# Will this change to a Trainium2 kernel pass its check?

The kernel runs 3 model parts in a row (bertb, ebf, cerebras) on the 8 cores of one Trainium2 chip. It is written with Tile and Bass and kept as a source tree under src/, which a build step joins into one file. The check builds it, runs it in the instruction-level simulator with the race detector on, and compares the outputs with a reference. The source before the change passes.

## The change

~~~diff
--- a/src/bertb/load.py
+++ b/src/bertb/load.py
@@ -10,8 +10,13 @@
 def projections(p):
     for name in ("k", "q", "v"):
         w, src = p.new("bertb.w" + name), p.ins["bertb_w_" + name][:, :].rearrange("(c k) n -> k c n", k=PARTS)
-        p.sp.dma_start(out=w[:, :, 0:64], in_=src[:, :, bass.ds(p.pid * 64, 64)])
-        p.sp.dma_start(out=w[:, :, 64:128], in_=src[:, :, bass.ds(p.pair * 64 + 512, 64)])
+        p.queue.dma_start(out=w[:, :, 0:64], in_=src[:, :, bass.ds(p.pid * 64, 64)])
+        p.queue.dma_start(out=w[:, :, 64:128], in_=src[:, :, bass.ds(p.pair * 64 + 512, 64)])
+def output_projection(p):
+    wo, src = p.new("bertb.wo"), p.ins["bertb_w_o"]
+    p.sp.dma_start(out=wo[0:64, :, :], in_=src[0:512, :].rearrange("(r d) n -> d r n", d=64))
+    for odd in range(2):
+        p.sp.dma_start(out=wo[64:128, odd::2, :], in_=src[512:768, :].rearrange("(r d) n -> d r n", d=64))
 def residuals(p):
     for part, lo in ((MAIN, SPLIT), (HEAD, 0)):
         p.sp.dma_start(out=p.new("bertb.x_" + part.name)[:], in_=p.ins["bertb_x"][bass.ds(p.pid * part.rows + lo, part.rows), :])
--- a/src/bertb/mix.py
+++ b/src/bertb/mix.py
@@ -5,12 +5,12 @@
     return exchange.Round(p, [p.new("bertb.mixT_" + part.name)[:] for part in (MAIN, HEAD)]).open()
 def send(p, r, part):
     r.all_to_all(p.get("bertb.stage_" + part.name)[:], "R p (S t) -> S p R t", t=part.rows)
-def project(p, bank, stream, part, wide):
+def project(p, bank, part, wide):
     name, n, mixT = part.name, part.rows, p.get("bertb.mixT_" + part.name)
     ps = wide.next([1024], parts=n)
     terms = [(p.get("ident")[:n, :n], p.get("bertb.x_" + name)[:]), bank.term(p, "b_o", n)]
-    wo = [stream.take(f"bertb.wo{i}") for i in range(2)]
-    rows(p, ps, terms + [(mixT[:, r, :], wo[r // 4][:, r % 4, :]) for r in range(8)], D)
+    wo = p.get("bertb.wo")
+    rows(p, ps, terms + [(mixT[:, r, :], wo[:, r, :]) for r in range(8)], D)
     return ps
 def normal(p, part, ps):
     norm.normal_rows(p, p.new("bertb.z_" + part.name), ps, part.rows)
--- a/src/bertb/plan.py
+++ b/src/bertb/plan.py
@@ -25,17 +25,9 @@
     for name in ("b_o", "b_down", "g_m", "b_m"):
         bank.add(name, "bertb_" + name, 0, D)
     return bank
-def wo_source(half):
-    def source(p):
-        src, r0 = p.ins["bertb_w_o"], 4 * half
-        out = [((slice(0, 64), slice(None), slice(None)), src[r0 * 64 : (r0 + 4) * 64, :].rearrange("(r d) n -> d r n", d=64))]
-        shared = src[512 + r0 * 32 : 512 + r0 * 32 + 128, :].rearrange("(r d) n -> d r n", d=64)
-        return out + [((slice(64, 128), slice(odd, 4, 2), slice(None)), shared) for odd in range(2)]
-    return source
 def loads():
-    out = [Load(f"bertb.wo{i}", [4, D], wo_source(i)) for i in range(2)]
-    out += [Load("bertb.up", [KC * FF], packed_source("bertb_w_up", 4), slots=4)]
-    return out + [Load(f"bertb.down{i}", [KC, D], rows_source("bertb_w_down", i * KC, KC)) for i in range(4)]
+    up = Load("bertb.up", [KC * FF], packed_source("bertb_w_up", 4), slots=4)
+    return [up] + [Load(f"bertb.down{i}", [KC, D], rows_source("bertb_w_down", i * KC, KC)) for i in range(4)]
 def bufs():
     b = []
     def add(key, free, first, last, dtype=BF16, **kw):
@@ -46,6 +38,7 @@
         add(name, [KC, 128], "b.load", "b.qkv")
     for name in ("qT", "kA", "kB"):
         add(name, [TOKENS], "b.load", "b.attn")
+    add("wo", [8, D], "b.load", "b.mix")
     add("qB", [TOKENS // 2], "b.qkv", "b.attn")
     add("v", [QT, 128], "b.qkv", "b.attn")
     add("p", [TOKENS], "b.attn", "b.attn", slots=3)
--- a/src/cerebras/attention.py
+++ b/src/cerebras/attention.py
@@ -5,17 +5,24 @@
 def emit(p, cols, ring):
     qT, kT, v, stage = (p.get("cerebras.qT"), p.get("cerebras.kT"), p.get("cerebras.v"), p.new("cerebras.stage"))
     causal, shared = p.get("cerebras.causal"), p.get("cerebras.causal_b")
-    units = [(qT[:, 0, t * PARTS : (t + 1) * PARTS], 0, causal[:, t, :], [(4 * t, None)]) for t in range(QT)]
-    units.append((p.get("cerebras.qB")[:], 1, shared[:], [(0, constants.EVEN), (4, constants.ODD)]))
-    for q, head, mask, places in units:
-        s, probs, pT, scratch, mix = (ring.next([TOKENS]), p.new("cerebras.p"), p.new("cerebras.pT"), p.new("cerebras.s"), p.new("cerebras.mix"))
-        p.pe.matmul(s[:], lhsT=q, rhs=kT[:, head, :], start=True, stop=True)
-        total = exp_rows_biased(p, probs[:], s[:], mask, scratch[:], PARTS, scratch[:])
-        transpose_probs(p, ring, probs, pT[:], PARTS, PARTS, range(QT), "dve")
-        o = ring.next([PARTS])
+    units = [(p.get("cerebras.qB")[:], 1, shared[:], [(0, constants.EVEN), (4, constants.ODD)])]
+    units += [(qT[:, 0, t * PARTS : (t + 1) * PARTS], 0, causal[:, t, :], [(4 * t, None)]) for t in range(QT)]
+    probs, totals, scores = ([], [], [])
+    for q, head, mask, _ in units:
+        scores.append(ring.next([TOKENS]))
+        p.pe.matmul(scores[-1][:], lhsT=q, rhs=kT[:, head, :], start=True, stop=True)
+    for (q, head, mask, _), s in zip(units, scores):
+        probs.append(p.new("cerebras.p"))
+        totals.append(exp_rows_biased(p, probs[-1][:], s[:], mask, PARTS))
+    outs = []
+    for (q, head, mask, _), x in zip(units, probs):
+        pT, o = p.new("cerebras.pT"), ring.next([PARTS])
+        transpose_probs(p, ring, x, pT[:], PARTS, PARTS, range(QT), "dve")
         weighted_rows(p, o[:], lambda i: pT[:, i, :], lambda i: v[:, i, head * 128 : (head + 1) * 128], QT)
+        outs.append(o)
+    for (q, head, mask, places), o, total in zip(units, outs, totals):
+        mix, oT = p.new("cerebras.mix"), ring.next([PARTS], BF16)
         p.dve.tensor_scalar(out=mix[:], in0=o[:], scalar1=inverse(p, total, PARTS), scalar2=None, op0=ALU.mult)
-        oT = ring.next([PARTS], BF16)
         p.pe.transpose(oT[:], mix[:], p.get("ident")[:])
         for at, keep in places:
             put(p, stage[:, at : at + 4, head, :], oT[:].rearrange("p (s t) -> p s t", t=OWN), cols.col(p, f"v{head}"), keep)
--- a/src/cerebras/plan.py
+++ b/src/cerebras/plan.py
@@ -65,7 +65,6 @@
         add(name, [2, TOKENS], "qkv", "attn")
     add("qB", [PARTS], "qkv", "attn")
     add("v", [QT, 256], "qkv", "attn")
-    add("s", [TOKENS], "attn", "attn", F32, slots=3)
     add("p", [TOKENS], "attn", "attn", slots=3)
     add("pT", [QT, PARTS], "attn", "attn", slots=3)
     add("mix", [PARTS], "attn", "attn", slots=3)
--- a/src/common/constants.py
+++ b/src/common/constants.py
@@ -28,7 +28,7 @@
     p.pool.memset(p.new("neg_half")[:], -0.5)
 def load_masks(p):
     table = p.nc.inline_tensor(mask_table(), name="core_masks")
-    p.sp.dma_start(out=p.new("masks")[:], in_=table[bass.ds(p.pid, 1), :, :].rearrange("a p c -> (a p) c"))
+    p.queue.dma_start(out=p.new("masks")[:], in_=table[bass.ds(p.pid, 1), :, :].rearrange("a p c -> (a p) c"))
 def mask(p, column, lo=0, hi=PARTS, n=1):
     return p.get("masks")[lo:hi, column : column + n]
 
--- a/src/common/program.py
+++ b/src/common/program.py
@@ -6,9 +6,9 @@
         self.flip = 0
     def stage(self, name):
         self.arena.now = name
-    def read_index(self):
-        self.pid = self.sp.partition_id()
-        self.pair = self.nc.s_assert_within(self.pid >> 1, 0, 3)
+    def read_index(self, engine):
+        pid = engine.partition_id()
+        self.pid, self.pair, self.queue = pid, self.nc.s_assert_within(pid >> 1, 0, 3), engine
     def evac_engine(self):
         self.flip ^= 1
         return "dve" if self.flip else "act"
--- a/src/common/softmax.py
+++ b/src/common/softmax.py
@@ -1,9 +1,9 @@
 from src.common.types import ALU, AF, BF16, F32, PARTS
-def exp_rows_biased(p, probs, scores, bias, scratch, rows, flat):
+def exp_rows_biased(p, probs, scores, bias, rows):
     top = p.small.tile([PARTS, 1], F32, name="top")
-    p.dve.tensor_tensor_reduce(out=scratch, in0=scores, in1=bias, op0=ALU.add, op1=ALU.min, scale=-1.0, scalar=1e30, accum_out=top[:rows, :])
+    p.dve.tensor_tensor_reduce(out=scores, in0=scores, in1=bias, op0=ALU.add, op1=ALU.min, scale=-1.0, scalar=1e30, accum_out=top[:rows, :])
     total = p.small.tile([PARTS, 1], F32, name="total")
-    p.act.activation(probs, flat, AF.Exp, bias=top[:rows, :], scale=-1.0, accum_out=total[:rows, :])
+    p.act.activation(probs, scores, AF.Exp, bias=top[:rows, :], scale=-1.0, accum_out=total[:rows, :])
     return total[:rows, :]
 def inverse(p, total, rows):
     inv = p.small.tile([PARTS, 1], F32, name="inv")
--- /dev/null
+++ b/src/common/warm.py
@@ -0,0 +1,5 @@
+def warm(p, n, bank):
+    ps, moving = p.arena.banks(bank, [512], name="warm"), p.get("ident")[:].unsqueeze(1).to_broadcast([128, 4, 128])
+    for _ in range(n):
+        p.pe.matmul(ps[:].rearrange("p (a b) -> p a b", a=4), lhsT=p.get("ident")[:], rhs=moving, start=True, stop=True)
+
--- a/src/ebf/attention.py
+++ b/src/ebf/attention.py
@@ -22,10 +22,10 @@
     c, pos = h // 2, stream.take(f"ebf.pos{h // 6}")
     q, k_all = p.get("ebf.qO" if h % 2 else "ebf.qE"), p.get("ebf.k_all")[:].rearrange("p r (c t) -> p r c t", t=OWN)
     halves = lambda x: x.rearrange("p (i t) -> p i t", i=2)
-    s, probs, scratch = ring.next([2, 512], parts=COLS), p.new("ebf.p"), p.new("ebf.s")
+    s, probs = ring.next([2, 512], parts=COLS), p.new("ebf.p")
     for i in range(2):
         p.pe.matmul(s[:, i, :HALF], lhsT=q[:, c, :], rhs=k_all[:, 4 * i : 4 * i + 4, c, :], start=True, stop=True)
-    total = exp_rows_biased(p, probs[:], s[:, :, :HALF], halves(pos[:, h % 6, :]), halves(scratch[:]), COLS, scratch[:])
+    total = exp_rows_biased(p, halves(probs[:]), s[:, :, :HALF], halves(pos[:, h % 6, :]), COLS)
     if h % 6 == 5:
         stream.done(f"ebf.pos{h // 6}")
     return probs, total
--- a/src/ebf/plan.py
+++ b/src/ebf/plan.py
@@ -22,8 +22,8 @@
 def loads():
     out = [Load("ebf." + key, [KC * D], packed_source("ebf_w_" + key[1])) for key in ("wk", "wv", "wq")]
     out += [Load(f"ebf.in{2 - i}", [KC, FF], packed_cols_source("ebf_w_in", (1 - i) * FF, FF), slots=2) for i in range(2)]
-    out += [Load(f"ebf.out{i}", [KC, D], rows_source("ebf_w_out", i * KC, KC)) for i in range(2)]
-    out += [Load(f"ebf.pos{i}", [HEADS // 2, TOKENS], position_source(i), parts=COLS) for i in range(2)]
+    pos = [Load(f"ebf.pos{i}", [HEADS // 2, TOKENS], position_source(i), parts=COLS) for i in range(2)]
+    out += pos[:1] + [Load(f"ebf.out{i}", [KC, D], rows_source("ebf_w_out", i * KC, KC)) for i in range(2)] + pos[1:]
     half = lambda i: Load(f"ebf.merge{i}", [KC, D], rows_source("ebf_w_merge", i * KC, KC))
     out += [half(1), Load("ebf.wo", [KC * D], packed_source("ebf_w_o")), half(0)]
     out += [Load("ebf.mup", [KC * FF], packed_source("ebf_w_mup", 2), slots=2)]
@@ -41,7 +41,7 @@
         return out + [(rows(HALO + OWN, COLS), view(0, HALO)[:, :, bass.ds(before, TOKENS)])]
     return source
 def taps():
-    cols = Columns("taps", "b.load", "b.qkv", "e.attn")
+    cols = Columns("taps", "b.load", "b.mix", "b.ffn")
     cols.add("taps", TAPS * FC, matrix("ebf_taps"))
     cols.add("merge_taps", MERGE_TAPS * FC, matrix("ebf_merge_taps"))
     return cols
@@ -49,19 +49,19 @@
     b = []
     def add(key, free, first, last, dtype=BF16, **kw):
         b.append(Buf("ebf." + key, free, dtype, first, last, **kw))
-    add("diag", [TAPS * FC, 128], "b.attn", "e.attn")
-    add("merge_diag", [MERGE_TAPS * FC, 128], "b.attn", "e.merge")
+    add("diag", [TAPS * FC, 128], "b.ffn", "e.attn")
+    add("merge_diag", [MERGE_TAPS * FC, 128], "b.ffn", "e.merge")
     add("z", [D], "e.front", "e.front", parts=OWN)
     add("ends", [2, KC, HALO], "e.front", "e.front")
-    add("edges", [8, 2 * KC * HALO], "b.ffn", "e.kv")
+    add("edges", [8, 2 * KC * HALO], "e.front", "e.kv")
     add("pick", [2, KC * HALO, 8], "e.kv", "e.kv", F32)
     add("halo", [2, KC * HALO], "e.kv", "e.kv", F32)
     add("hA", [KC, COLS], "e.front", "e.kv")
     add("hG", [KC, COLS], "e.front", "e.gate")
     add("k_own", [KC, OWN], "e.kv", "e.kv")
     add("v_own", [D], "e.kv", "e.kv", parts=OWN)
-    add("k_all", [8, KC * OWN], "b.ffn", "e.attn")
-    add("v_all", [8, D], "b.ffn", "e.attn", parts=OWN)
+    add("k_all", [8, KC * OWN], "e.front", "e.attn")
+    add("v_all", [8, D], "e.front", "e.attn", parts=OWN)
     add("qE", [KC, COLS], "b.attn", "e.attn")
     add("qO", [KC, COLS], "b.attn", "e.attn")
     add("gate", [FC, COLS], "e.gate", "e.attn")
@@ -70,7 +70,6 @@
     add("gated", [FC, NEAR], "e.attn", "e.attn")
     add("pair", [FC, NEAR], "e.attn", "e.merge")
     add("merged", [FC, OWN], "e.attn", "e.merge")
-    add("s", [TOKENS], "e.attn", "e.attn", F32, parts=COLS, slots=2)
     add("p", [TOKENS], "e.attn", "e.attn", parts=COLS, slots=2)
     add("pT", [8, COLS], "e.attn", "e.attn", parts=OWN, slots=2)
     add("mix", [D], "e.attn", "e.merge", parts=COLS)
--- a/src/schedule.py
+++ b/src/schedule.py
@@ -23,6 +23,8 @@
 from src.common.program import Program
 from src.common.stream import Stream
 from src.common.types import BF16
+from src.common.warm import warm
+from src.common.weave import Filler
 from src.common.weave import run as run_all
 from src.common.weave import weave
 from src.ebf import attention as ebf_attention
@@ -68,27 +70,28 @@
             cerebras(p, stream, cols[2], banks[2], narrow, spreads[1])
 def load(p, stream, cols, banks, taps):
     bertb_load.inputs(p)
-    p.read_index()
+    p.read_index(p.act)
     bertb_load.projections(p)
+    cols[0].load(p, p.act)
+    constants.load_masks(p)
     constants.emit(p)
     bertb_qkv.clear(p)
+    warm(p, 8, 5)
+    bertb_load.output_projection(p)
+    stream.start()
+    p.read_index(p.sp)
     taps.load(p, p.pool)
-    cols[0].load(p, p.sp)
-    constants.load_masks(p)
-    stream.start()
-    bertb_load.residuals(p)
     for b in banks:
         b.emit(p, p.pool)
     cols[1].load(p, p.pool)
     cols[2].load(p, p.sp)
+    bertb_load.residuals(p)
 def bertb(p, stream, cols, bank, taps, narrow, wide):
     p.stage("b.qkv")
     bertb_qkv.emit(p, cols[0], narrow)
-    taps.turn(p, 7)
     p.stage("b.attn")
     r, lanes = bertb_mix.open_round(p), Lanes(p, "bertb")
     ebf_front.clear_queries(p)
-    ebf_front.diagonals(p, taps, "ebf.diag", "taps", TAPS * FC, FC)
     for part in PARTS_HERE:
         p.new("bertb.mix_" + part.name)
         p.new("bertb.stage_" + part.name)
@@ -96,34 +99,37 @@
     bertb_mix.send(p, r, MAIN)
     bertb_mix.send(p, r, HEAD)
     r.close()
-    ebf_front.diagonals(p, taps, "ebf.merge_diag", "merge_taps", MERGE_TAPS * FC, FC)
     p.stage("b.mix")
     bertb_qkv.spread_norm_rows(p, bank, narrow)
-    cols[1].turn(p, 3)
-    cols[2].turn(p, 3)
-    bertb_mix.normal(p, MAIN, bertb_mix.project(p, bank, stream, MAIN, wide))
-    rows = bertb_mix.project(p, bank, stream, HEAD, wide)
-    stream.done("bertb.wo0", "bertb.wo1")
+    for c in (taps, cols[1], cols[2]):
+        c.turn(p, 3)
+    bertb_mix.normal(p, MAIN, bertb_mix.project(p, bank, MAIN, wide))
+    rows = bertb_mix.project(p, bank, HEAD, wide)
     bertb_mix.turn(p, cols[0], MAIN, narrow)
     bertb_mix.normal(p, HEAD, rows)
     p.stage("b.ffn")
+    ebf_front.diagonals(p, taps, "ebf.diag", "taps", TAPS * FC, FC)
     run_all(bertb_ffn.up(p, cols[0], stream, MAIN, narrow))
     bertb_mix.turn(p, cols[0], HEAD, narrow)
+    run_all(bertb_ffn.up(p, cols[0], stream, HEAD, narrow))
+    stream.done("bertb.up")
+    stream.hold()
     run_all(bertb_ffn.down_main(p, bank, stream, wide))
+    ebf_front.diagonals(p, taps, "ebf.merge_diag", "merge_taps", MERGE_TAPS * FC, FC)
 def ebf(p, stream, all_cols, banks, narrow, wide, spread):
     cols, bank = all_cols[1], banks[1]
+    p.stage("e.front")
     y0 = [bertb_out.tensor(p, part) for part in PARTS_HERE]
     r = ebf_kv.open_round(p, bertb_out.places(*y0))
     spread.emit(p, p.nc.inline_tensor(cerebras_tables.average(64), name="average64"))
-    p.stage("e.front")
     ebf_front.normal(p)
-    run_all(bertb_ffn.up(p, all_cols[0], stream, HEAD, narrow))
-    stream.done("bertb.up")
-    stream.hold()
-    ebf_front.own(p, r, cols, narrow)
+    head = Filler(bertb_ffn.down_head(p, banks[0], stream, BankRing(p.arena, [2, 3], "h"), spread))
+    head.some(22)
+    few = BankRing(p.arena, [0, 1], "k")
+    ebf_front.own(p, r, cols, few)
     p.stage("e.kv")
-    arrived = ebf_kv.emit(p, r, cols, bank, stream, wide, narrow)
-    run_all(bertb_ffn.down_head(p, banks[0], stream, narrow, spread))
+    arrived = ebf_kv.emit(p, r, cols, bank, stream, wide, few)
+    head.rest()
     stream.done(*(f"bertb.down{i}" for i in range(4)))
     ebf_front.halo(p, cols)
     ebf_gate.queries(p, cols, stream, narrow)
@@ -140,7 +146,6 @@
     cerebras_tables.consts(p)
     ebf_merge.finish(p, cols, stream, BankRing(p.arena, [2, 3, 4, 5], "m"))
     bertb_out.store(p, *y0)
-    stream.hold()
     p.stage("e.mlp")
     ebf_mlp.emit(p, cols, bank, stream, wide, narrow)
 def cerebras(p, stream, cols, bank, narrow, spread):
@@ -148,17 +153,20 @@
     y1_rows = ebf_out.rows(p)
     r = cerebras_front.open_round(p, y1_rows)
     spread.emit(p, p.nc.inline_tensor(cerebras_tables.average(32), name="average32"))
-    stream.resume(cerebras_front.emit(p, r, narrow))
+    cerebras_front.emit(p, r, narrow)
+    warm(p, 20, 7)
     cerebras_front.spread(p, cols)
     p.stage("c.qkv")
+    cerebras_qkv.emit(p, cols, stream, narrow)
     ebf_out.send(p, r)
-    cerebras_qkv.emit(p, cols, stream, narrow)
     cerebras_front.residual(p, y1_rows)
     p.stage("c.attn")
-    cerebras_attention.emit(p, cols, narrow)
+    cerebras_attention.emit(p, cols, BankRing(p.arena, range(8), "c"))
     cerebras_mix.send(p, r)
+    warm(p, 16, 7)
     p.stage("c.mix")
     cerebras_mix.emit(p, r, cols, bank, stream, narrow, spread)
+    warm(p, 16, 7)
     p.stage("c.ffn")
     ebf_out.store(p, y1_rows)
     cerebras_ffn.emit(p, r, cols, stream, BankRing(p.arena, [0, 1], "f"))
~~~

## Review

The change moves output weights and loads, adds warm matmuls and splits down_head around other work. src/common/stream.py is the place of the streamed weights. How do start, take, done, hold and resume order the loads, and which engine issues them?

~~~text
$ cat -n src/common/stream.py | sed -n '1,72p'
1	from src.common import order
2	from src.common.arena import Buf
3	from src.common.types import BF16, PARTS
4	SLOT = 9216
5	SLOTS = 11
6	UNDER_WAY = 3
7	class Load:
8	    def __init__(self, key, shape, source, parts=PARTS, slots=1):
9	        self.key, self.shape, self.source, self.parts, self.slots = key, list(shape), source, parts, slots
10	class Stream:
11	    def __init__(self, p, loads):
12	        self.p, self.loads, self.tiles, self.next, self.held = p, loads, {}, 0, False
13	        self.sems = [p.tc.alloc_semaphore(f"stream{i}") for i in range(UNDER_WAY)]
14	        self.at, self.oldest, self.over = self._positions(), 0, set()
15	    def _positions(self):
16	        out, n = {}, 0
17	        for load in self.loads:
18	            if n % SLOTS + load.slots > SLOTS:
19	                n += SLOTS - n % SLOTS
20	            out[load.key] = n
21	            n += load.slots
22	        assert len(out) == len(self.loads)
23	        return out
24	    @staticmethod
25	    def bufs(first, last):
26	        return [Buf("ring", [SLOT // 2], BF16, first, last, slots=SLOTS, at=0)]
27	    def start(self):
28	        self._fill()
29	    def _fill(self, after=None):
30	        while self.next < len(self.loads):
31	            load = self.loads[self.next]
32	            used = self.at[self.loads[self.oldest].key] if self.oldest < self.next else self.at[load.key]
33	            if self.at[load.key] + load.slots - used > SLOTS:
34	                return
35	            section = self._issue(load)
36	            if after is not None:
37	                order.behind(self.p, section, after.ins)
38	    def _issue(self, load):
39	        p, sem = self.p, self.sems[self.next % len(self.sems)]
40	        self.next += 1
41	        at = p.arena.bufs["ring"].at + self.at[load.key] % SLOTS * SLOT
42	        tile = self.tiles[load.key] = p.arena.sbuf.tile([load.parts, *load.shape], BF16, name=load.key.replace(".", "_"), offset=at)
43	        pieces = load.source(p)
44	        with p.tc.tile_critical(name="load_" + load.key, done={(sem, 16 * len(pieces)): [tile[:]]}) as section:
45	            for part, src in pieces:
46	                p.sp.dma_start(out=tile[part], in_=src).then_inc(sem, 16)
47	        return section
48	    def take(self, key):
49	        assert key in self.tiles, f"{key} is not under way yet"
50	        return self.tiles[key]
51	    def done(self, *keys):
52	        self.over |= set(keys)
53	        while self.oldest < self.next and self.loads[self.oldest].key in self.over:
54	            self.oldest += 1
55	        if not self.held:
56	            self._fill()
57	    def hold(self):
58	        self.held = True
59	    def resume(self, after=None):
60	        self.held = False
61	        self._fill(after)
62	ALL = (slice(None),) * 3
63	def rows_source(name, lo, n):
64	    return lambda p: [(ALL, p.ins[name][lo * PARTS : (lo + n) * PARTS, :].rearrange("(c k) n -> k c n", k=PARTS))]
65	def packed_source(name, pieces=1):
66	    def source(p):
67	        src = p.ins[name][:, :].rearrange("(k c) n -> k (c n)", k=PARTS)
68	        n = src.shape[1] // pieces
69	        return [((slice(None), slice(i * n, (i + 1) * n)), src[:, i * n : (i + 1) * n]) for i in range(pieces)]
70	    return source
71	def packed_cols_source(name, lo, n):
72	    return lambda p: [(ALL, p.ins[name][:, lo : lo + n].rearrange("(k c) n -> k c n", k=PARTS))]
~~~

src/schedule.py is the file that sequences the stages. In which order does the unchanged source run its stages, and how are the rings built?

~~~text
$ cat -n src/schedule.py | sed -n '28,107p'
28	from src.ebf import attention as ebf_attention
29	from src.ebf import front as ebf_front
30	from src.ebf import gate as ebf_gate
31	from src.ebf import kv as ebf_kv
32	from src.ebf import merge as ebf_merge
33	from src.ebf import mlp as ebf_mlp
34	from src.ebf import out as ebf_out
35	from src.ebf import plan as ebf_plan
36	from src.ebf.config import FC, MERGE_TAPS, TAPS
37	STAGES = ["b.load", "b.qkv", "b.attn", "b.mix", "b.ffn", "e.front", "e.kv", "e.gate", "e.attn", "e.merge", "e.mlp"]
38	STAGES += ["c.front", "c.qkv", "c.attn", "c.mix", "c.ffn", "c.out"]
39	ENGINES = {getattr(mybir.EngineType, name) for name in ("PE", "Activation", "DVE", "Pool", "SP")}
40	def hand_over():
41	    return [
42	        Buf("y0.main", [768], BF16, "b.ffn", "e.merge", parts=96),
43	        Buf("y0.head", [384], BF16, "e.kv", "e.merge"),
44	        Buf("y1.own", [768], BF16, "e.mlp", "c.qkv", parts=96),
45	    ]
46	def all_loads():
47	    return bertb_plan.loads() + ebf_plan.loads() + cerebras_plan.loads()
48	def run(tc, ins, outs):
49	    cols = [bertb_plan.columns(), ebf_plan.columns(), cerebras_plan.columns()]
50	    banks = [bertb_plan.row_bank(), ebf_plan.row_bank(), cerebras_plan.row_bank()]
51	    bufs = constants.bufs(STAGES[0], STAGES[-1]) + Stream.bufs(STAGES[0], STAGES[-1]) + hand_over()
52	    bufs += bertb_plan.bufs() + ebf_plan.bufs() + cerebras_plan.bufs()
53	    taps = ebf_plan.taps()
54	    spreads = Blocked("average64", 64, 768, "b.ffn", "e.kv"), Blocked("average32", 32, 1536, "c.front", "c.ffn")
55	    for x in (*cols, *banks, taps, *spreads):
56	        bufs += x.bufs()
57	    arena = Arena(tc, STAGES, bufs)
58	    with tc.sbuf_pool(name="small", bufs=6) as small, tc.sbuf_pool(name="arena", bufs=1) as sbuf, tc.psum_pool(name="banks", bufs=1) as psum:
59	        arena.open(sbuf, psum)
60	        p = Program(tc, ins, outs, arena)
61	        p.small = small
62	        stream = Stream(p, all_loads())
63	        narrow, wide = BankRing(arena, [0, 1, 2, 3], "n"), BankRing(arena, [4, 6], "w")
64	        with tc.manual_schedule(engines=ENGINES):
65	            load(p, stream, cols, banks, taps)
66	            bertb(p, stream, cols, banks[0], taps, narrow, wide)
67	            ebf(p, stream, cols, banks, narrow, wide, spreads[0])
68	            cerebras(p, stream, cols[2], banks[2], narrow, spreads[1])
69	def load(p, stream, cols, banks, taps):
70	    bertb_load.inputs(p)
71	    p.read_index()
72	    bertb_load.projections(p)
73	    constants.emit(p)
74	    bertb_qkv.clear(p)
75	    taps.load(p, p.pool)
76	    cols[0].load(p, p.sp)
77	    constants.load_masks(p)
78	    stream.start()
79	    bertb_load.residuals(p)
80	    for b in banks:
81	        b.emit(p, p.pool)
82	    cols[1].load(p, p.pool)
83	    cols[2].load(p, p.sp)
84	def bertb(p, stream, cols, bank, taps, narrow, wide):
85	    p.stage("b.qkv")
86	    bertb_qkv.emit(p, cols[0], narrow)
87	    taps.turn(p, 7)
88	    p.stage("b.attn")
89	    r, lanes = bertb_mix.open_round(p), Lanes(p, "bertb")
90	    ebf_front.clear_queries(p)
91	    ebf_front.diagonals(p, taps, "ebf.diag", "taps", TAPS * FC, FC)
92	    for part in PARTS_HERE:
93	        p.new("bertb.mix_" + part.name)
94	        p.new("bertb.stage_" + part.name)
95	    bertb_attention.emit(p, cols[0], lanes, bertb_attention.units(MAIN) + bertb_attention.units(HEAD))
96	    bertb_mix.send(p, r, MAIN)
97	    bertb_mix.send(p, r, HEAD)
98	    r.close()
99	    ebf_front.diagonals(p, taps, "ebf.merge_diag", "merge_taps", MERGE_TAPS * FC, FC)
100	    p.stage("b.mix")
101	    bertb_qkv.spread_norm_rows(p, bank, narrow)
102	    cols[1].turn(p, 3)
103	    cols[2].turn(p, 3)
104	    bertb_mix.normal(p, MAIN, bertb_mix.project(p, bank, stream, MAIN, wide))
105	    rows = bertb_mix.project(p, bank, stream, HEAD, wide)
106	    stream.done("bertb.wo0", "bertb.wo1")
107	    bertb_mix.turn(p, cols[0], MAIN, narrow)
~~~

Those lines showed an eleven-slot stream ring issued from p.sp with three semaphores, and a manual schedule. Hazards: the change drops one hold and one resume; if these were not a pair, fills might stop. How do later stages hold and resume before the change?

~~~text
$ cat -n src/schedule.py | sed -n '107,168p'
107	    bertb_mix.turn(p, cols[0], MAIN, narrow)
108	    bertb_mix.normal(p, HEAD, rows)
109	    p.stage("b.ffn")
110	    run_all(bertb_ffn.up(p, cols[0], stream, MAIN, narrow))
111	    bertb_mix.turn(p, cols[0], HEAD, narrow)
112	    run_all(bertb_ffn.down_main(p, bank, stream, wide))
113	def ebf(p, stream, all_cols, banks, narrow, wide, spread):
114	    cols, bank = all_cols[1], banks[1]
115	    y0 = [bertb_out.tensor(p, part) for part in PARTS_HERE]
116	    r = ebf_kv.open_round(p, bertb_out.places(*y0))
117	    spread.emit(p, p.nc.inline_tensor(cerebras_tables.average(64), name="average64"))
118	    p.stage("e.front")
119	    ebf_front.normal(p)
120	    run_all(bertb_ffn.up(p, all_cols[0], stream, HEAD, narrow))
121	    stream.done("bertb.up")
122	    stream.hold()
123	    ebf_front.own(p, r, cols, narrow)
124	    p.stage("e.kv")
125	    arrived = ebf_kv.emit(p, r, cols, bank, stream, wide, narrow)
126	    run_all(bertb_ffn.down_head(p, banks[0], stream, narrow, spread))
127	    stream.done(*(f"bertb.down{i}" for i in range(4)))
128	    ebf_front.halo(p, cols)
129	    ebf_gate.queries(p, cols, stream, narrow)
130	    p.stage("e.gate")
131	    ebf_gate.first(p, cols, bank, stream, wide, narrow)
132	    stream.resume(arrived)
133	    p.stage("e.attn")
134	    pair = BankRing(p.arena, [0, 1], "g")
135	    total = lambda: p.arena.banks(0, [1024], parts=96, name="x3")
136	    weave(ebf_attention.emit(p, stream), chain(ebf_gate.second(p, cols, stream, pair), ebf_merge.start(p, bank, stream, total)), 1.0)
137	    bertb_out.send(p, r)
138	    r.close()
139	    p.stage("e.merge")
140	    cerebras_tables.consts(p)
141	    ebf_merge.finish(p, cols, stream, BankRing(p.arena, [2, 3, 4, 5], "m"))
142	    bertb_out.store(p, *y0)
143	    stream.hold()
144	    p.stage("e.mlp")
145	    ebf_mlp.emit(p, cols, bank, stream, wide, narrow)
146	def cerebras(p, stream, cols, bank, narrow, spread):
147	    p.stage("c.front")
148	    y1_rows = ebf_out.rows(p)
149	    r = cerebras_front.open_round(p, y1_rows)
150	    spread.emit(p, p.nc.inline_tensor(cerebras_tables.average(32), name="average32"))
151	    stream.resume(cerebras_front.emit(p, r, narrow))
152	    cerebras_front.spread(p, cols)
153	    p.stage("c.qkv")
154	    ebf_out.send(p, r)
155	    cerebras_qkv.emit(p, cols, stream, narrow)
156	    cerebras_front.residual(p, y1_rows)
157	    p.stage("c.attn")
158	    cerebras_attention.emit(p, cols, narrow)
159	    cerebras_mix.send(p, r)
160	    p.stage("c.mix")
161	    cerebras_mix.emit(p, r, cols, bank, stream, narrow, spread)
162	    p.stage("c.ffn")
163	    ebf_out.store(p, y1_rows)
164	    cerebras_ffn.emit(p, r, cols, stream, BankRing(p.arena, [0, 1], "f"))
165	    cerebras_ffn.total(p, bank, narrow, spread)
166	    p.stage("c.out")
167	    cerebras_out.emit(p, r)
168	    r.close()
~~~

Every hold has its resume: line 122 pairs with 132, and lines 143 and 151 are both dropped. Which uses of pid, pair, read_index and the engines' DMA starts exist, so that registers match engines?

~~~text
$ grep -rnE 'p\.pid|p\.pair|read_index|dma_start|exp_rows_biased|partition_id' src
src/ebf/plan.py:33:        src, n, pid = p.ins["ebf_pos_bias"][:, :], HEADS // 2, p.pid
src/ebf/attention.py:2:from src.common.softmax import exp_rows_biased, inverse, transpose_probs, weighted_rows
src/ebf/attention.py:28:    total = exp_rows_biased(p, probs[:], s[:, :, :HALF], halves(pos[:, h % 6, :]), halves(scratch[:]), COLS, scratch[:])
src/ebf/out.py:8:    p.sp.dma_start(out=p.outs[1].rearrange("(r q) f -> q r f", q=OWN), in_=rows)
src/schedule.py:71:    p.read_index()
src/common/stream.py:46:                p.sp.dma_start(out=tile[part], in_=src).then_inc(sem, 16)
src/common/rowbank.py:18:            queue.dma_start(out=t[part : part + 1, col : col + n], in_=p.ins[source][lo : lo + n].rearrange("(c f) -> c f", c=1))
src/common/constants.py:31:    p.sp.dma_start(out=p.new("masks")[:], in_=table[bass.ds(p.pid, 1), :, :].rearrange("a p c -> (a p) c"))
src/common/columns.py:34:                last = queue.dma_start(out=dst, in_=src)
src/common/columns.py:37:            last = queue.dma_start(out=raw[:, at : at + chunks], in_=p.ins[name][:].rearrange("(q c) -> q c", q=PARTS))
src/common/blocked.py:10:        p.sp.dma_start(out=p.new(self.key)[:], in_=table[:, :])
src/common/program.py:9:    def read_index(self):
src/common/program.py:10:        self.pid = self.sp.partition_id()
src/common/softmax.py:2:def exp_rows_biased(p, probs, scores, bias, scratch, rows, flat):
src/cerebras/tables.py:14:    p.sp.dma_start(out=raw[:], in_=nc.inline_tensor(pick(), name="pick")[:, :])
src/cerebras/front.py:23:    p.sp.dma_start(out=p.new("cerebras.x")[:], in_=tokens[bass.ds(p.pid * OWN, OWN), :])
src/cerebras/plan.py:12:        return [one(p.pid * PARTS), one(p.pair * PARTS + 1024)]
src/cerebras/plan.py:21:    own = lambda p: [(None, p.ins["cerebras_b_up"][bass.ds(p.pid * FF_OWN, FF_OWN)].rearrange("(c f) -> c f", f=PARTS))]
src/cerebras/plan.py:33:        return [(place(0), view[:, :, bass.ds(p.pid * PARTS, PARTS)]), (place(PARTS), view[:, :, bass.ds(p.pair * PARTS + 1024, PARTS)])]
src/cerebras/plan.py:38:        return [((slice(None),) * 3, view[:, 6 * half : 6 * half + 6, bass.ds(p.pid * FF_OWN, FF_OWN)])]
src/cerebras/plan.py:42:        view = p.ins["cerebras_w_down"][bass.ds(p.pid * FF_OWN, FF_OWN), :].rearrange("(c k) n -> k c n", k=PARTS)
src/cerebras/attention.py:3:from src.common.softmax import exp_rows_biased, inverse, transpose_probs, weighted_rows
src/cerebras/attention.py:13:        total = exp_rows_biased(p, probs[:], s[:], mask, scratch[:], PARTS, scratch[:])
src/cerebras/out.py:7:        p.sp.dma_start(out=out[j], in_=every[j * OWN : (j + 1) * OWN, :, :])
src/bertb/plan.py:11:        own = v[bass.ds(p.pid * 64, 64)].rearrange("(c f) -> c f", c=1)
src/bertb/plan.py:12:        shared = v[bass.ds(p.pair * 64 + 512, 64)].rearrange("(c f) -> c f", c=1)
src/bertb/load.py:9:        p.sp.dma_start(out=x[:, lo:hi, :], in_=view[:, lo:hi, :])
src/bertb/load.py:13:        p.sp.dma_start(out=w[:, :, 0:64], in_=src[:, :, bass.ds(p.pid * 64, 64)])
src/bertb/load.py:14:        p.sp.dma_start(out=w[:, :, 64:128], in_=src[:, :, bass.ds(p.pair * 64 + 512, 64)])
src/bertb/load.py:17:        p.sp.dma_start(out=p.new("bertb.x_" + part.name)[:], in_=p.ins["bertb_x"][bass.ds(p.pid * part.rows + lo, part.rows), :])
src/bertb/out.py:13:        p.sp.dma_start(out=p.outs[0][part.lo : part.hi, :], in_=rows)
~~~

Schedule lines 126 to 127 show that down_head runs in e.kv, and line 43 that y0.head is planned from e.kv. What does down_head yield, allocate and on which banks, and could 22 steps reach y0.head in e.front?

~~~text
$ cat -n src/bertb/ffn.py | sed -n '1,44p'
1	from src.bertb.config import D, FC, HEAD, KC, MAIN
2	from src.common import norm
3	from src.common.linear import evac, features, rows_pieces
4	from src.common.types import AF
5	def up(p, cols, stream, part, ring):
6	    name, n = part.name, part.rows
7	    hT, hid = p.get("bertb.hT_" + name), p.new("bertb.hid_" + name)
8	    w = stream.take("bertb.up")[:].rearrange("q (c n) -> q c n", c=KC)
9	    for m in range(FC):
10	        ps = ring.next([n])
11	        features(p, ps[:], lambda k: w[:, k, m * 128 : (m + 1) * 128], lambda k: hT[:, k, :], KC)
12	        evac(p, hid[:, m, :], ps[:], bias=cols.col(p, "b_up", m), func=AF.Gelu_apprx_tanh)
13	        yield
14	def down_main(p, bank, stream, wide):
15	    n, hT, hid = MAIN.rows, p.get("bertb.hT_main"), p.get("bertb.hid_main")
16	    ps, w = wide.next([1024], parts=n), [stream.take(f"bertb.down{i}") for i in range(4)]
17	    terms = [bank.term(p, "b_down", n)] + [(hid[:, k, :], w[k // KC][:, k % KC, :]) for k in range(FC)]
18	    yield from rows_pieces(p, ps, terms, D, residual(p, hT))
19	    mean, rstd = norm.row_stats(p, [ps[:, 0:384], ps[:, 384:768]], n)
20	    gain, bias = p.get("bertb.gain"), p.get("bertb.bias")
21	    norm.normalize_affine(p, p.new("y0.main")[:], ps[:, :D], mean, rstd, gain[:n, :], bias[:n, :], p.new("bertb.t_main")[:])
22	def residual(p, hT):
23	    for c in range(KC):
24	        first = -(-(512 - c) // KC)
25	        for lo, hi in ((0, first), (first, 128)):
26	            yield hT[:, c, :], p.get("ident")[:, lo:hi], slice(KC * lo + c, KC * (hi - 1) + c + 1, KC)
27	def down_head(p, bank, stream, ring, spread):
28	    n, hT, hid = HEAD.rows, p.get("bertb.hT_head"), p.get("bertb.hid_head")
29	    ps, w = ring.next([512]), [stream.take(f"bertb.down{i}") for i in range(4)]
30	    ones, row = bank.term(p, "b_down", n)
31	    terms = [(ones, lambda cols: row[:, cols])]
32	    terms += [(hid[:, k, :], lambda cols, k=k: w[k // KC][:, k % KC, cols]) for k in range(FC)]
33	    out = ps[:, : spread.span]
34	    pieces = spread.rows(p, out, terms)
35	    next(pieces)
36	    for c in range(KC):
37	        per = spread.span // KC
38	        for j in range(spread.blocks):
39	            tile = out[j * n : (j + 1) * n, c :: KC]
40	            p.pe.matmul(tile, lhsT=hT[:, c, :], rhs=p.get("ident")[:, j * per : (j + 1) * per], start=False, stop=False, skip_group_check=True, tile_position=(0, j * n))
41	    yield from pieces
42	    mean, rstd = norm.spread_stats(p, ring, out, p.get(spread.key)[:])
43	    gain, bias, t = p.get("bertb.gain_head"), p.get("bertb.bias_head"), p.new("bertb.t_head")
44	    norm.normalize_affine(p, p.new("y0.head")[:], out, mean, rstd, gain[:], bias[:], t[:])
~~~

The change imports Filler from src/common/weave.py, a file that the change does not touch. Does Filler exist there, and what do some and rest do?

~~~text
$ cat -n src/common/weave.py | sed -n '1,19p'
1	def run(pieces):
2	    for _ in pieces:
3	        pass
4	class Filler:
5	    def __init__(self, pieces):
6	        self.pieces = iter(pieces)
7	    def some(self, n):
8	        for _ in range(n):
9	            if next(self.pieces, self) is self:
10	                return
11	    def rest(self):
12	        run(self.pieces)
13	def weave(one, other, ratio):
14	    due, fill = 0.0, Filler(other)
15	    for _ in one:
16	        due += ratio
17	        fill.some(int(due))
18	        due -= int(due)
19	    fill.rest()
~~~

The Filler lines show its existence. down_head opens y0.head and t_head only after its pieces end. schedule.py line 54 builds Blocked with 64 and 768, and down_head pulls its pieces. How many yields does src/common/blocked.py give before the tile y0.head is opened, against the 22 steps in e.front?

~~~text
$ cat -n src/common/blocked.py | sed -n '1,19p'
1	from src.common.arena import Buf
2	from src.common.types import F32, PARTS
3	class Blocked:
4	    def __init__(self, key, own, width, first, last):
5	        self.key, self.own, self.blocks, self.span = key, own, PARTS // own, width * own // PARTS
6	        self.first, self.last = first, last
7	    def bufs(self):
8	        return [Buf(self.key, [PARTS], F32, self.first, self.last)]
9	    def emit(self, p, table):
10	        p.sp.dma_start(out=p.new(self.key)[:], in_=table[:, :])
11	    def cols(self, j):
12	        return slice(j * self.span, (j + 1) * self.span)
13	    def rows(self, p, out, terms):
14	        for i, (stationary, moving) in enumerate(terms):
15	            for j in range(self.blocks):
16	                at = slice(j * self.own, (j + 1) * self.own)
17	                tile = (stationary.base_partition(), j * self.own)
18	                p.pe.matmul(out[at, : self.span], lhsT=stationary, rhs=moving(self.cols(j)), start=i == 0, stop=i == len(terms) - 1, tile_position=tile)
19	            yield
~~~

Blocked.rows yields once per term. The cerebras attention now holds all score banks at once. How many banks does transpose_probs of src/common/softmax.py take?

~~~text
$ cat -n src/common/softmax.py | sed -n '1,22p'
1	from src.common.types import ALU, AF, BF16, F32, PARTS
2	def exp_rows_biased(p, probs, scores, bias, scratch, rows, flat):
3	    top = p.small.tile([PARTS, 1], F32, name="top")
4	    p.dve.tensor_tensor_reduce(out=scratch, in0=scores, in1=bias, op0=ALU.add, op1=ALU.min, scale=-1.0, scalar=1e30, accum_out=top[:rows, :])
5	    total = p.small.tile([PARTS, 1], F32, name="total")
6	    p.act.activation(probs, flat, AF.Exp, bias=top[:rows, :], scale=-1.0, accum_out=total[:rows, :])
7	    return total[:rows, :]
8	def inverse(p, total, rows):
9	    inv = p.small.tile([PARTS, 1], F32, name="inv")
10	    p.dve.reciprocal(inv[:rows, :], total)
11	    return inv[:rows, :]
12	def transpose_probs(p, ring, probs, out, rows, parts, tiles, engine):
13	    ps = ring.next([len(tiles), rows], BF16, parts)
14	    for i, t in enumerate(tiles):
15	        p.pe.transpose(ps[:, i, :], probs[:rows, t * parts : (t + 1) * parts], p.get("ident")[:rows, :rows])
16	    if engine == "dve":
17	        p.dve.tensor_copy(out, ps[:])
18	    else:
19	        p.act.copy(out, ps[:])
20	def weighted_rows(p, out, probs_t, values, tiles):
21	    for i in range(tiles):
22	        p.pe.matmul(out, lhsT=probs_t(i), rhs=values(i), start=i == 0, stop=i == tiles - 1)
~~~

softmax.py printed one ring bank for each unit's transposes. What do src/cerebras/plan.py lines give for load order and slots, with stream fills to stay within eleven slots after the dropped hold?

~~~text
$ cat -n src/cerebras/plan.py | sed -n '1,80p'
1	import concourse.bass as bass
2	from src.cerebras.config import BLOCKS, D, FC, FF_OWN, KC, OWN, QT, SPAN, TOKENS
3	from src.common.arena import Buf
4	from src.common.columns import Columns, whole
5	from src.common.rowbank import RowBank
6	from src.common.stream import Load, rows_source
7	from src.common.types import BF16, F32, PARTS
8	def head_rows(name):
9	    def source(p):
10	        v = p.ins[name]
11	        one = lambda at: v[bass.ds(at, PARTS)].rearrange("(c f) -> c f", c=1)
12	        return [one(p.pid * PARTS), one(p.pair * PARTS + 1024)]
13	    return source
14	def columns():
15	    cols = Columns("cerebras", "b.load", "b.mix", "c.ffn")
16	    for name in ("q", "k", "v"):
17	        for i in range(2):
18	            cols.add(f"{name}{i}", 1, lambda p, n=name, i=i: [(None, head_rows(f"cerebras_b_{n}")(p)[i])])
19	    for name in ("g_a", "b_a", "g_m", "b_m"):
20	        cols.add(name, KC, whole("cerebras_" + name))
21	    own = lambda p: [(None, p.ins["cerebras_b_up"][bass.ds(p.pid * FF_OWN, FF_OWN)].rearrange("(c f) -> c f", f=PARTS))]
22	    cols.add("b_up", FC, own)
23	    return cols
24	def row_bank():
25	    bank = RowBank("cerebras.bias_rows", D, "b.load", "c.ffn")
26	    for name in ("b_o", "b_down"):
27	        bank.add(name, "cerebras_" + name, 0, D)
28	    return bank
29	def head_source(name):
30	    def source(p):
31	        view = p.ins["cerebras_w_" + name][:, :].rearrange("(c k) n -> k c n", k=PARTS)
32	        place = lambda lo: (slice(None), slice(None), slice(lo, lo + PARTS))
33	        return [(place(0), view[:, :, bass.ds(p.pid * PARTS, PARTS)]), (place(PARTS), view[:, :, bass.ds(p.pair * PARTS + 1024, PARTS)])]
34	    return source
35	def up_source(half):
36	    def source(p):
37	        view = p.ins["cerebras_w_up"][:, :].rearrange("(c k) n -> k c n", k=PARTS)
38	        return [((slice(None),) * 3, view[:, 6 * half : 6 * half + 6, bass.ds(p.pid * FF_OWN, FF_OWN)])]
39	    return source
40	def down_source(half):
41	    def source(p):
42	        view = p.ins["cerebras_w_down"][bass.ds(p.pid * FF_OWN, FF_OWN), :].rearrange("(c k) n -> k c n", k=PARTS)
43	        return [((slice(None),) * 3, view[:, 3 * half : 3 * half + 3, :])]
44	    return source
45	def loads():
46	    heads = [Load("cerebras.w" + name, [KC, 256], head_source(name)) for name in ("q", "k", "v")]
47	    wo = [Load(f"cerebras.wo{i}", [3, D], rows_source("cerebras_w_o", 3 * i, 3)) for i in range(4)]
48	    ffn = [Load(f"cerebras.up{i}", [6, FF_OWN], up_source(i)) for i in range(2)]
49	    ffn += [Load(f"cerebras.down{i}", [3, D], down_source(i)) for i in range(2)]
50	    return heads + wo + ffn
51	def bufs():
52	    b = []
53	    def add(key, free, first, last, dtype=BF16, **kw):
54	        b.append(Buf("cerebras." + key, free, dtype, "e.merge" if first == "setup" else "c." + first, "e.merge" if last == "setup" else "c." + last, **kw))
55	    add("pick32", [2 * OWN], "setup", "setup", F32)
56	    add("pick", [2, OWN], "setup", "ffn")
57	    add("causal", [QT, TOKENS], "setup", "attn", F32)
58	    add("causal_b", [TOKENS], "setup", "attn", F32)
59	    add("z_own", [768], "front", "front", parts=96)
60	    add("zT_own", [6, 96], "front", "front")
61	    add("zT", [8, 6 * 96], "front", "front")
62	    add("h", [KC, TOKENS], "front", "qkv")
63	    add("x", [768], "front", "mix", parts=OWN)
64	    for name in ("qT", "kT"):
65	        add(name, [2, TOKENS], "qkv", "attn")
66	    add("qB", [PARTS], "qkv", "attn")
67	    add("v", [QT, 256], "qkv", "attn")
68	    add("s", [TOKENS], "attn", "attn", F32, slots=3)
69	    add("p", [TOKENS], "attn", "attn", slots=3)
70	    add("pT", [QT, PARTS], "attn", "attn", slots=3)
71	    add("mix", [PARTS], "attn", "attn", slots=3)
72	    add("stage", [8, 2, OWN], "attn", "mix")
73	    add("mixT", [8, 2, OWN], "front", "mix")
74	    add("x2", [SPAN], "mix", "ffn", F32)
75	    add("z", [SPAN], "mix", "mix")
76	    add("scaled", [KC, OWN], "mix", "mix", F32)
77	    add("hT_own", [KC, OWN], "mix", "mix")
78	    add("hT", [8, KC * OWN], "front", "ffn")
79	    add("hid", [FC, 2, 8, 16], "ffn", "ffn")
80	    add("part", [2, D], "ffn", "ffn")
~~~

cerebras plan gave three slots for p, pT and mix. Stage and critical lines are known from schedule.py and stream.py, yet not how Tile enforces them. Which lines in docs tell what done= of tile_critical and manual_schedule order guarantee?

~~~text
$ grep -rnE 'done=|manual_schedule|shared_outs|accum_out|local_sem' docs
(library or docs, not printed)
~~~

The arena must still fit with bertb.wo of eight rows and shorter k_all, v_all and diag lives. Which sizes, lives and load order does src/ebf/plan.py give before the change?

~~~text
$ cat -n src/ebf/plan.py | sed -n '1,80p'
1	import concourse.bass as bass
2	from src.common.arena import Buf
3	from src.common.columns import Columns, matrix, whole
4	from src.common.rowbank import RowBank
5	from src.common.stream import Load, packed_cols_source, packed_source, rows_source
6	from src.common.types import BF16, F32
7	from src.ebf.config import COLS, D, FC, FF, HALO, HEADS, KC, MERGE_TAPS, NEAR, OWN, SPAN, TAPS, TOKENS
8	def columns():
9	    cols = Columns("ebf", "b.load", "b.mix", "e.mlp")
10	    for name, chunks in (("b_q", KC), ("b_k", KC), ("b_o", KC), ("b_in", 2 * FC), ("g_s", FC), ("b_s", FC), ("b_out", KC), ("b_mup", FC)):
11	        cols.add(name, chunks, whole("ebf_" + name))
12	    for name in ("g_a", "b_a", "g_g", "b_g", "g_m", "b_m"):
13	        cols.pack(name, KC, "ebf_" + name)
14	    return cols
15	def row_bank():
16	    bank = RowBank("ebf.bias_rows", D, "b.load", "e.mlp")
17	    for name in ("b_v", "b_merge", "b_mdown"):
18	        bank.add(name, "ebf_" + name, 0, D)
19	    for i in range(2):
20	        bank.add(f"b_in{i}", "ebf_b_in", FF + i * D, D)
21	    return bank
22	def loads():
23	    out = [Load("ebf." + key, [KC * D], packed_source("ebf_w_" + key[1])) for key in ("wk", "wv", "wq")]
24	    out += [Load(f"ebf.in{2 - i}", [KC, FF], packed_cols_source("ebf_w_in", (1 - i) * FF, FF), slots=2) for i in range(2)]
25	    out += [Load(f"ebf.out{i}", [KC, D], rows_source("ebf_w_out", i * KC, KC)) for i in range(2)]
26	    out += [Load(f"ebf.pos{i}", [HEADS // 2, TOKENS], position_source(i), parts=COLS) for i in range(2)]
27	    half = lambda i: Load(f"ebf.merge{i}", [KC, D], rows_source("ebf_w_merge", i * KC, KC))
28	    out += [half(1), Load("ebf.wo", [KC * D], packed_source("ebf_w_o")), half(0)]
29	    out += [Load("ebf.mup", [KC * FF], packed_source("ebf_w_mup", 2), slots=2)]
30	    return out + [Load(f"ebf.mdown{i}", [KC, D], rows_source("ebf_w_mdown", i * KC, KC)) for i in range(2)]
31	def position_source(half):
32	    def source(p):
33	        src, n, pid = p.ins["ebf_pos_bias"][:, :], HEADS // 2, p.pid
34	        view = lambda step, rows: bass.AP(tensor=src.tensor, offset=half * n * SPAN, ap=[[step, rows], [SPAN, n], [1, SPAN - step * (rows - 1)]])
35	        not_first, is_last = (p.nc.s_assert_within(x >> 3, 0, 1) for x in (pid + 7, pid + 1))
36	        before = p.nc.s_assert_within(not_first + (7 - pid) * OWN + (TOKENS - 1 - 7 * OWN), 0, TOKENS - 1)
37	        after = p.nc.s_assert_within(is_last + (7 - pid) * OWN - 1, 0, TOKENS - 1)
38	        rows = lambda lo, hi: (slice(lo, hi), slice(None), slice(None))
39	        out = [(rows(HALO, HALO + OWN), view(1, OWN)[:, :, bass.ds((7 - pid) * OWN, TOKENS)])]
40	        out.append((rows(0, HALO), view(0, HALO)[:, :, bass.ds(after, TOKENS)]))
41	        return out + [(rows(HALO + OWN, COLS), view(0, HALO)[:, :, bass.ds(before, TOKENS)])]
42	    return source
43	def taps():
44	    cols = Columns("taps", "b.load", "b.qkv", "e.attn")
45	    cols.add("taps", TAPS * FC, matrix("ebf_taps"))
46	    cols.add("merge_taps", MERGE_TAPS * FC, matrix("ebf_merge_taps"))
47	    return cols
48	def bufs():
49	    b = []
50	    def add(key, free, first, last, dtype=BF16, **kw):
51	        b.append(Buf("ebf." + key, free, dtype, first, last, **kw))
52	    add("diag", [TAPS * FC, 128], "b.attn", "e.attn")
53	    add("merge_diag", [MERGE_TAPS * FC, 128], "b.attn", "e.merge")
54	    add("z", [D], "e.front", "e.front", parts=OWN)
55	    add("ends", [2, KC, HALO], "e.front", "e.front")
56	    add("edges", [8, 2 * KC * HALO], "b.ffn", "e.kv")
57	    add("pick", [2, KC * HALO, 8], "e.kv", "e.kv", F32)
58	    add("halo", [2, KC * HALO], "e.kv", "e.kv", F32)
59	    add("hA", [KC, COLS], "e.front", "e.kv")
60	    add("hG", [KC, COLS], "e.front", "e.gate")
61	    add("k_own", [KC, OWN], "e.kv", "e.kv")
62	    add("v_own", [D], "e.kv", "e.kv", parts=OWN)
63	    add("k_all", [8, KC * OWN], "b.ffn", "e.attn")
64	    add("v_all", [8, D], "b.ffn", "e.attn", parts=OWN)
65	    add("qE", [KC, COLS], "b.attn", "e.attn")
66	    add("qO", [KC, COLS], "b.attn", "e.attn")
67	    add("gate", [FC, COLS], "e.gate", "e.attn")
68	    add("both", [FF], "e.gate", "e.attn", parts=COLS)
69	    add("u", [FC, COLS], "e.attn", "e.attn")
70	    add("gated", [FC, NEAR], "e.attn", "e.attn")
71	    add("pair", [FC, NEAR], "e.attn", "e.merge")
72	    add("merged", [FC, OWN], "e.attn", "e.merge")
73	    add("s", [TOKENS], "e.attn", "e.attn", F32, parts=COLS, slots=2)
74	    add("p", [TOKENS], "e.attn", "e.attn", parts=COLS, slots=2)
75	    add("pT", [8, COLS], "e.attn", "e.attn", parts=OWN, slots=2)
76	    add("mix", [D], "e.attn", "e.merge", parts=COLS)
77	    add("mixT", [KC, COLS], "e.merge", "e.merge")
78	    add("x3", [D], "e.merge", "e.mlp", F32, parts=OWN)
79	    add("zM", [D], "e.mlp", "e.mlp", parts=OWN)
80	    add("hM", [KC, OWN], "e.mlp", "e.mlp")
~~~

In docs/trainium-docs/programming-models/02-tile.md, line 147 on critical sections with done= has counts from section entry, and line 184 on the manual schedule has written order. How do entry and waits of sections that share a semaphore get ordered?

~~~text
$ cat -n docs/trainium-docs/programming-models/02-tile.md | sed -n '138,188p'
(library or docs, not printed)
~~~

By 02-tile.md line 157, an increment of a semaphore listed in done= is held back until the section before it has made its full count (line 174 excepts increments from other cores), which closes the shared stream semaphores. The effect of accum_out over two free axes stays unread and counts as open, as do src/common/linear.py, src/bertb/out.py and the exact arena placement. The other hazards worked through came out ordered. Does the changed kernel pass the check?

## Verdict

1. The change alters loading engines, stream order, stage lives, and PSUM rings, and makes the softmax write over its scores in place. For the engines listed in manual_schedule, 02-tile.md line 184 has written order inside the region and leaves allocation and the waits for data to Tile.
2. Stream: without wo0 and wo1, positions are up 0, down 4-7, wk, wv, wq 8-10, in2 11, in1 13, pos0 15, out 16-17, pos1 18, merge1, wo, merge0 19-21, mup 22, mdown 24-25. At line 132 the oldest is pos0; 25+1-15=11 fits, so takes before e.mlp find their loads. The later hold and resume vanish together. Shared semaphores are listed in done= and incremented by this core's own loads, so each section's increments come after the full count of the one before (lines 157 and 174).
3. Registers: act loads use act's pid; position and cerebras sources are called after the SP read. The loads of start() use none.
4. down_head: blocked.py yields once per term, and one piece is consumed inside. If FC is 24 (four downs, KC 6), 24 remain, so 22 cannot open y0.head in e.front. Bank 2 stays apart from k [0,1] and wide 4-7.
5. Cerebras: with two query tiles (likely), scores take 0-2, o 3, 5, 7, transposes 4, 6, 0, oT 1-3; bank 3 was read by then. Three slots suffice.
6. Open: accum_out over two axes, exact placement, src/bertb/out.py. The weightiest, a cycle of waits on SP or PSUM, likely does not arise.

Forecast: passes.

## The check

~~~text
tile_stack_bertb_ebf_cerebras.py: 44 modules, 1641 lines
Relative error of output 0 in the simulator: 3.565e-03
Relative error of output 1 in the simulator: 5.371e-03
Relative error of output 2 in the simulator: 5.911e-03
1 passed
~~~

## What the pass rests on

The check passed, with relative errors 3.565e-03, 5.371e-03 and 5.911e-03. The candidate is the choice of banks 0 and 1 for ring k while the suspended down_head holds bank 2 of ring h. What does 02-tile.md say of tiles placed with offset over a live tile?

~~~text
$ grep -rnE 'offset=|waiting for tile slot|overlap.*tile|released? (early|when|after|at)' docs/trainium-docs/programming-models/02-tile.md
(library or docs, not printed)
~~~

How does transpose_halves in src/common/linear.py draw banks from the ring?

~~~text
$ cat -n src/common/linear.py | sed -n '1,41p'
1	from src.common.types import AF, ALU, BF16, PARTS
2	from src.common.weave import run
3	def cuts(n, step=512):
4	    return [(lo, min(lo + step, n)) for lo in range(0, n, step)]
5	def features(p, out, weight, moving, chunks):
6	    for k in range(chunks):
7	        p.pe.matmul(out, lhsT=weight(k), rhs=moving(k), start=k == 0, stop=k == chunks - 1)
8	def rows(p, out, terms, width, blocks=()):
9	    run(rows_pieces(p, out, terms, width, blocks))
10	def rows_pieces(p, out, terms, width, blocks=(), start=True, stop=True):
11	    spans = cuts(width)
12	    for i, (stationary, moving) in enumerate(terms):
13	        for lo, hi in spans:
14	            p.pe.matmul(out[:, lo:hi], lhsT=stationary, rhs=moving[:, lo:hi], start=start and i == 0, stop=stop and i == len(terms) - 1)
15	        for left, right, columns in blocks if i == 0 else ():
16	            p.pe.matmul(out[:, columns], lhsT=left, rhs=right, start=False, stop=False, skip_group_check=True)
17	        yield
18	def evac(p, out, x, bias=None, scale=None, engine=None, func=None):
19	    if func is not None:
20	        return p.act.activation(out, x, func, bias=bias if bias is not None else 0.0, scale=1.0)
21	    engine = engine or p.evac_engine()
22	    if scale is not None:
23	        return p.dve.tensor_scalar(out=out, in0=x, scalar1=bias, scalar2=scale, op0=ALU.add, op1=ALU.mult)
24	    if engine == "dve":
25	        if bias is None:
26	            return p.dve.tensor_copy(out, x)
27	        return p.dve.tensor_scalar(out=out, in0=x, scalar1=bias, scalar2=None, op0=ALU.add)
28	    return p.act.copy(out, x) if bias is None else p.act.activation(out, x, AF.Identity, bias=bias, scale=1.0)
29	def transpose_chunks(p, ring, src, rows, chunks, parts=PARTS, lo=0, packed=0):
30	    ps = ring.next([chunks, rows], BF16, parts)
31	    for c in range(chunks):
32	        cols = slice(lo + c, packed * parts, packed) if packed else slice((lo + c) * parts, (lo + c + 1) * parts)
33	        p.pe.transpose(ps[:, c, :], src[:rows, cols], p.get("ident")[:rows, :rows])
34	    return ps
35	def transpose_halves(p, ring, src, rows, chunks, packed=0):
36	    half = chunks // 2
37	    out = []
38	    for lo, engine in ((0, "dve"), (half, "act")):
39	        ps = transpose_chunks(p, ring, src, rows, half, lo=lo, packed=packed)
40	        out += [(engine, lo + c, ps[:, c, :], ps) for c in range(half)]
41	    return out
~~~

Which lines of src/schedule.py build BankRing or use few and head?

~~~text
$ grep -rnE 'BankRing\(|few|head\.' src/schedule.py
65:        narrow, wide = BankRing(arena, [0, 1, 2, 3], "n"), BankRing(arena, [4, 6], "w")
126:    head = Filler(bertb_ffn.down_head(p, banks[0], stream, BankRing(p.arena, [2, 3], "h"), spread))
127:    head.some(22)
128:    few = BankRing(p.arena, [0, 1], "k")
129:    ebf_front.own(p, r, cols, few)
131:    arrived = ebf_kv.emit(p, r, cols, bank, stream, wide, few)
132:    head.rest()
140:    pair = BankRing(p.arena, [0, 1], "g")
147:    ebf_merge.finish(p, cols, stream, BankRing(p.arena, [2, 3, 4, 5], "m"))
164:    cerebras_attention.emit(p, cols, BankRing(p.arena, range(8), "c"))
172:    cerebras_ffn.emit(p, r, cols, stream, BankRing(p.arena, [0, 1], "f"))
~~~

By line 48 of 02-tile.md, Tile holds back the first write of a tile placed with offset= until the last use of each tile that was written before it on the same bytes; transpose_halves draws two banks, and lines 126 to 132 suspend down_head. Does the kernel stop at the build when ring k also draws bank 2?

Line 128 of src/schedule.py keeps ring k on banks 0 and 1, off bank 2, where down_head has an unfinished accumulation between head.some(22) at line 127 and head.rest() at line 132. With ring k on banks 2 and 3, the first transposes of ebf_front.own write bank 2. They must wait for the last use of down_head's tile, whose remaining matmuls stand later on PE in the written order. PE would then wait for itself, so Tile's scheduler should find a cycle at the build and refuse the kernel as a deadlock.

~~~diff
--- a/src/schedule.py
+++ b/src/schedule.py
@@ -125,7 +125,7 @@
     ebf_front.normal(p)
     head = Filler(bertb_ffn.down_head(p, banks[0], stream, BankRing(p.arena, [2, 3], "h"), spread))
     head.some(22)
-    few = BankRing(p.arena, [0, 1], "k")
+    few = BankRing(p.arena, [2, 3], "k")
     ebf_front.own(p, r, cols, few)
     p.stage("e.kv")
     arrived = ebf_kv.emit(p, r, cols, bank, stream, wide, few)
~~~

Likely a deadlock at the build: Tile's scheduler likely reports PE work of ebf_front.own waiting for a tile slot on bank 2, while down_head's last matmuls stand behind it on PE; the 8 cores should never run.

~~~text
tile_stack_bertb_ebf_cerebras.py: 44 modules, 1641 lines
E   concourse.bass_interp.DeadlockException: Deadlock detected!
E   Tile k2_b2_1800 (needed by I-1801, InstMatmult from src/common/linear.py:33) is waiting for a slot of tag 'offset=4096 bytes=2048 bufs=1 align_bytes=32' of pool 'banks' (bufs=1); all of that tag's slots are held by h1_b2_1738.
E   If the tiles on a line above must be live at the same time, raise bufs= for their tag or give some of them another tag.
E   If tiles on the same bytes must be live at the same time, give one of them other bytes, for example with offset= or a larger ring window.
Core 0 deadlocked waiting for tile slot k2_b2_1800 (space=PSUM, bytes=262144, tag=Some("offset=4096 bytes=2048 bufs=1 align_bytes=32_banks_101")) in I-1801
(cores stuck: [0]; every core's waits and its program are in check.log)
1 failed
~~~

## Why

In src/schedule.py, head.some(22) leaves down_head's accumulation unfinished in tile h1_b2 on PSUM bank 2; head.rest() writes its remaining matmuls later on PE, which is listed for the manual schedule. In between, ring k gives ebf_front.own and ebf_kv.emit banks 0 and 1, and the changed kernel passed. With ring k on banks 2 and 3, Tile's scheduler stopped the build: k2_b2, needed by a transpose at src/common/linear.py:33 written ahead of those matmuls, waited for a slot held by h1_b2. That run isolates this bank choice; neither run isolates the change's stream order, index registers or stage lives.

The kernel was built when no other tile was placed on down_head's bank between its first and last matmul, and was refused when a transpose tile was placed there in between.

Read before the verdict: src/common/stream.py:1-72, src/schedule.py:28-107, src/schedule.py:107-168, src/bertb/ffn.py:1-44, src/common/weave.py:1-19, src/common/blocked.py:1-19, src/common/softmax.py:1-22, src/cerebras/plan.py:1-80, src/ebf/plan.py:1-80, docs/trainium-docs/programming-models/02-tile.md:138-188.
